# Will this change to a Trainium2 kernel pass its check?

The kernel runs 3 model parts in a row (switch, bloom560, glmedge) on the 8 cores of one Trainium2 chip. It is written with Tile and Bass and kept as a source tree under src/, which a build step joins into one file. The check builds it, runs it in the instruction-level simulator with the race detector on, and compares the outputs with a reference. The source before the change passes.

## The change

~~~diff
--- a/src/bloom560/attention.py
+++ b/src/bloom560/attention.py
@@ -2,6 +2,9 @@
 from src.common.kernel import ACTF, ALU
 PHASES = ((0, 0), (1, 0), (0, 1), (1, 1))
 SLOTS = 4
+V = (slice(0, 128), slice(2, 130))
+OWN = (slice(0, 64), slice(63, 127))
+SUM = (64, 127)
 class Phase:
     def __init__(self, k, x, t):
         self.k, self.x, self.t = k, x, t
@@ -69,16 +72,16 @@
             k.act.wait(nc.tensor, t["sent", self.x - 2])
         k.act.wait(nc.tensor, t["exp", s])
         for i in range(first, 4 * c + 4):
-            out = a.bank(6 + self.x % 2)[:, 65 * (i - 4 * c) : 65 * (i - 4 * c) + 65]
+            out = a.bank(6 + self.x % 2)[:, 128 * (i - 4 * c) : 128 * (i - 4 * c) + 128]
             p = a.pt2[:, s % SLOTS, 128 * (i - first) : 128 * (i - first) + 128]
-            last = nc.tensor.matmul(out, p, a.v2[:, j, self.h, :], start=j == 0 and i == first, stop=i == j, skip_group_check=True)
+            last = nc.tensor.matmul(out, p, a.v2[:, j, V[self.h]], start=j == 0 and i == first, stop=i == j, skip_group_check=True)
         t["mix", s] = t["mixed", self.x] = k.pe(last)
     def finish(self):
         k, a, nc, v, dve, bank = self.k, self.k.a, self.k.nc, self.k.nc.vector, self.k.dve, 6 + self.x % 2
-        out = a.bank(bank)[:, 0:260].rearrange("p (u e) -> p u e", u=4)
+        out = a.bank(bank).rearrange("p (u e) -> p u e", u=4)
         k.pe.wait(v, self.t["mixed", self.x])
-        dve.wait(v, dve(v.reciprocal(a.rec2[:, 0:4], out[:, :, 64])))
-        dve.wait(nc.tensor, dve(v.tensor_tensor(a.nat2[:], out[:, :, 0:64], a.rec2[:, 0:4].unsqueeze(2).broadcast_to([128, 4, 64]), op=ALU.mult)))
+        dve.wait(v, dve(v.reciprocal(a.rec2[:, 0:4], out[:, :, SUM[self.h]])))
+        dve.wait(nc.tensor, dve(v.tensor_tensor(a.nat2[:], out[:, :, OWN[self.h]], a.rec2[:, 0:4].unsqueeze(2).broadcast_to([128, 4, 64]), op=ALU.mult)))
         turned = a.bank(bank, dtype=BF)[0:64, 0:512]
         for u in range(4):
             last = nc.tensor.transpose(turned[:, 128 * u : 128 * u + 128], a.nat2[:, u, :], a.ident[:])
--- a/src/bloom560/plan.py
+++ b/src/bloom560/plan.py
@@ -9,7 +9,7 @@
     **stack(
         A0,
         ("y0b", [768], BF), ("z2", [768], BF), ("z2t", [2, 6, 64], BF), ("qa2", [1024], BF), ("ka2", [1024], BF), ("qb2", [1024], BF), ("kb2", [1024], BF),
-        ("vt2", [1024], BF), ("v2", [8, 2, 65], BF), ("pt2", [4, 512], BF), ("nat2", [4, 64], BF), end=A0 + 22_016,
+        ("vt2", [1024], BF), ("v2", [8, 130], BF), ("pt2", [4, 512], BF), ("nat2", [4, 64], BF), end=A0 + 22_016,
     ),
     **stack(A0 + 22_016, ("zall2_0", [8, 6, 64], BF), ("zall2_1", [8, 6, 64], BF), ("mix2", [8, 128], BF), ("got2", [8, 128], BF)),
     **stack(A0 + 22_016, ("hid2", [32, 128], BF), ("h3t", [8, 128], BF), ("z3", [1024], BF)),
--- a/src/bloom560/prepare.py
+++ b/src/bloom560/prepare.py
@@ -14,7 +14,7 @@
     k.dve.wait(v, tick)
     v.memset(a.ka2[64:66, :], 1.0)
     v.memset(a.kb2[0:2, :], 1.0)
-    k.dve(v.memset(a.v2[:, :, :, 64:65], 1.0))
+    k.dve(v.memset(a.v2[:, :, 64::65], 1.0))
 def alongside(k):
     a, g, v, s, pool, dve, act = k.a, k.nc.gpsimd, k.nc.vector, k.nc.scalar, k.pool, k.dve, k.act
     ints = a.alibi2[:, 1, :].bitcast(a.counti.dtype)
--- a/src/bloom560/qkv.py
+++ b/src/bloom560/qkv.py
@@ -24,6 +24,6 @@
     for i in range(4):
         last = nc.tensor.transpose(vt[:, 128 * i : 128 * i + 128], a.vt2[:, 512 * c + 128 * i : 512 * c + 128 * i + 128], a.ident[:])
     pe.wait(s, pe(last))
-    t["v"] = k.act, k.act(s.copy(a.v2[:, 4 * c : 4 * c + 4, :, 0:64], vt.rearrange("p (i h e) -> p i h e", i=4, h=2)))
+    t["v"] = k.act, k.act(s.copy(a.v2[:, 4 * c : 4 * c + 4, :].rearrange("p i (h e) -> p i h e", h=2)[:, :, :, 0:64], vt.rearrange("p (i h e) -> p i h e", i=4, h=2)))
     return t
 
--- a/src/bloom560/sections.py
+++ b/src/bloom560/sections.py
@@ -1,6 +1,6 @@
 from src.bloom560 import attention, front, load, mlp, outproj, prepare, qkv
 from src.common.norm import LN_EXP
-from src.common.order import section
+from src.common.order import finished, section
 from src.common.warm import warm
 from src.glmedge import front as glm_front
 from src.glmedge import load as glm_load
@@ -11,13 +11,15 @@
         k, "bloom_norm",
         pe="ps comb back_in ident z2 vrows wraw2 ba2 wext2 bx2 zeros",
         act="ps y0b mv2 z2t",
-        dve="ps y0b st2 mv2 z2 z2t cols bias2 qa2 qb2 ka2 kb2 v2",
+        dve="ps y0b st2 mv2 z2 cols bias2 qa2 qb2 ka2 kb2 v2",
     ):
         prepare.biases(k)
         warm(k, 6, 6)
         front.norm(k, *combine.combine(k))
+        finished(k, k.dve, "z2t")
         prepare.pad(k)
 def attend(k):
+    nc = k.nc
     with section(
         k, "bloom_attention",
         pe="ps ident wqkv2 zall2_0 zall2_1 vt2 qa2 qb2 ka2 kb2 cc2 future pt2 v2 nat2 zeros",
@@ -26,11 +28,16 @@
         pool="strip3 odd3",
     ):
         glm_front.constants(k)
-        load.load_up(k, (2, 7))
-        load.load_row_biases(k)
-        load.load_down(k, range(2, 7))
-        warm(k, 3, 30)
-        attention.attention(k, lambda c: qkv.project(k, c))
+        def project(c):
+            ticks = qkv.project(k, c)
+            if c:
+                k.pe.wait(nc.sync, k.pe.n)
+                load.load_up(k, (2, 7))
+                load.load_row_biases(k)
+                load.load_down(k, range(2, 5))
+            return ticks
+        warm(k, 3, 20)
+        attention.attention(k, project)
 def feed(k):
     nc = k.nc
     with section(
@@ -39,7 +46,7 @@
         act="ps mv2 shift2 z3 h3t gm2f bm2f hid2 cols y1b r3",
         dve="ps st2 mv2 shift2 z3 h3t gm2f bm2f y1b junk3 r3 odd3 odd3r odd3h x4own strip3 own3 g3 g3f w3g w3u",
     ):
-        late = load.load_down(k, (7,))
+        late = load.load_down(k, (5, 6, 7))
         gain = glm_load.load_gain(k)
         warm(k, 2, 12)
         ticks = outproj.project(k)
--- a/src/common/exchange.py
+++ b/src/common/exchange.py
@@ -22,16 +22,18 @@
             masks = [get_cc_xor_peer_info(arm.logical ^ r, r, node_id_4=arm.node_id_4).peer_dma_mask for r in range(1, 8)]
             cc.wait_inc(cc.sems[0], sum(mask.bit_count() for mask in masks), acquire=[every])
             store()
-def rows_to_rank0(k, tile, out):
+def rows_to_rank0(k, tile, every, out):
     sync, n = k.nc.sync, tile.shape[1]
-    every = k.nc.dram_tensor(f"{tile.display_name}_all", [8, 128, n], BF)
-    rows = out[:, :].rearrange("(b r j) f -> r b j f", b=4, r=8)
+    through_hbm = every is None
+    every = every if every is not None else k.nc.dram_tensor(f"{tile.display_name}_all", [8, 128, n], BF)
+    rows = out[:, :].rearrange("(b r j) f -> b j r f", b=4, r=8)
     def store():
         for b in range(4):
-            sync.dma_start(out=rows[0, b, :, :], in_=tile[32 * b : 32 * b + 32, :])
-        for r in range(1, 8):
-            sync.dma_start(out=rows[r, :, :, :], in_=every[r, :, :].rearrange("(b j) f -> b j f", b=4))
-    to_rank0(k, tile, every[:, :, :], lambda rank: every[rank, :, :], store)
+            sync.dma_start(out=rows[b, :, 0, :], in_=tile[32 * b : 32 * b + 32, :])
+            part = every[1:, 32 * b : 32 * b + 32, :].rearrange("r j f -> j r f") if through_hbm else every[32 * b : 32 * b + 32, 1:, :]
+            sync.dma_start(out=rows[b, :, 1:, :], in_=part)
+    place = (lambda rank: every[rank, :, :]) if through_hbm else (lambda rank: every[:, rank, :])
+    to_rank0(k, tile, every[:, :, :], place, store)
 def columns_to_rank0(k, tile, every, out):
     n = tile.shape[1]
     def store():
--- a/src/common/order.py
+++ b/src/common/order.py
@@ -13,19 +13,21 @@
             self.seen[engine] = tick
     def reset(self):
         self.n, self.seen = 0, {}
+def finished(k, counter, *names):
+    k.early.setdefault((counter.sem, counter.n), []).extend(getattr(k.a, x)[:] for x in names)
 @contextmanager
 def section(k, name, **uses):
     counters = dict(pe=k.pe, act=k.act, dve=k.dve, pool=k.pool)
     for c in counters.values():
         c.reset()
     k.stream.reset()
-    done = {}
+    k.early, done = {}, {}
     with k.tc.tile_critical(name=name, done=done):
         yield
         for which, names in uses.items():
             c = counters[which]
             assert c.n, (name, which)
             done.setdefault((c.sem, c.n), []).extend(getattr(k.a, x)[:] for x in names.split())
-        for key, tensors in k.stream.done.items():
+        for key, tensors in (*k.early.items(), *k.stream.done.items()):
             done.setdefault(key, []).extend(tensors)
 
--- a/src/glmedge/plan.py
+++ b/src/glmedge/plan.py
@@ -3,7 +3,7 @@
     **stack(WO2, ("w3g", [2, 8, 768], BF), ("w3u", [2, 8, 768], BF), end=A0 + 22_016),
     **stack(WU2, ("wd3", [6, 2048], BF)),
     **stack(A0 + 22_016, ("part3", [8, 256], BF), ("parts3", [8, 256], BF)),
-    **stack(WU2 + 24_576, ("y2all", [8, 256], BF)),
+    **stack(WU2 + 24_576, ("y2all", [8, 256], BF), ("y1all", [8, 1024], BF)),
     **stack(A0 + 30_208, ("hid3", [6, 128], BF), ("gate3", [768], F32), ("y2b", [256], BF), ("junk3", [512], BF), ("x4own", [8, 16], BF), end=A0 + 38_400),
     **stack(A0 + 45_088, ("x4", [8, 8, 16], BF)),
     **stack(
--- a/src/schedule.py
+++ b/src/schedule.py
@@ -14,12 +14,12 @@
         exchange(k, [(a.back_in[:], a.back[:])], rearrange=ROWS, sizes=dict(j=16))
         bloom.begin(k)
         exchange(k, [(out[:], a.z2t[:, c, :, :]) for c, out in enumerate((a.zall2_0, a.zall2_1))], repeat="R p k t -> S p R k t")
-        rows_to_rank0(k, a.y0b, k.outs[0])
         bloom.attend(k)
         exchange(k, [(a.got2[:], a.mix2[:])], rearrange=HEADS)
+        rows_to_rank0(k, a.y0b, None, k.outs[0])
         bloom.feed(k)
         exchange(k, [(a.x4[:], a.x4own[:])], repeat="R p k m -> S p R k m")
-        rows_to_rank0(k, a.y1b, k.outs[1])
+        rows_to_rank0(k, a.y1b, a.y1all, k.outs[1])
         glm.feed(k)
         exchange(k, [(a.parts3[:], a.part3[:])], rearrange="R p S f -> S p R f")
         glm.finish(k)
--- a/src/switch/experts.py
+++ b/src/switch/experts.py
@@ -22,9 +22,9 @@
     for c, tick in ready:
         c.wait(nc.tensor, tick)
     for m in range(FT):
-        out, cols = a.bank(5 + m % 2), slice(128 * m, 128 * m + 128)
-        if m >= 2:
-            dve.wait(nc.tensor, ticks[m - 2])
+        out, cols = a.bank((5, 6, 2, 3)[m % 4]), slice(128 * m, 128 * m + 128)
+        if m >= 4:
+            dve.wait(nc.tensor, ticks[m - 4])
         chain(nc, out[:, 0:SLOTS], ((a.w_e_gate[:, t, cols], a.hc[:, t, :]) for t in range(KT)))
         tick = pe(chain(nc, out[:, 256 : 256 + SLOTS], ((a.w_e_up[:, t, cols], a.hc[:, t, :]) for t in range(KT))))
         pe.wait(s, tick)
~~~

## Review

The diff's hunk in src/switch/experts.py lets the gate and up products rotate over banks 5, 6, 2 and 3 with a wait four tiles back, where it was banks 5 and 6 with a wait two back. Which banks do the later loops and the neighbours of this function use, and which waits guard their first writes?

~~~text
$ cat -n src/switch/experts.py | sed -n '1,75p'
1	from src.common.kernel import ACTF, ALU, chain
2	from src.switch.config import FT, KT, SLOTS
3	from src.switch.outproj import WIDE
4	def compaction(k):
5	    nc, a, pe = k.nc, k.a, k.pe
6	    ticks = []
7	    for bank, tiles in ((2, (0, 1)), (3, (2, 3)), (4, (4,)), (7, (5,))):
8	        outs = {t: a.bank(bank)[:, 256 * (t % 2) : 256 * (t % 2) + SLOTS] for t in tiles}
9	        for t in tiles:
10	            last = chain(nc, outs[t], ((a.sent_in[:, h, t::KT], a.compact[:, h, 0:SLOTS]) for h in range(2)))
11	        on_act = bank in (2, 4)
12	        eng, c = (nc.scalar, k.act) if on_act else (nc.vector, k.dve)
13	        pe.wait(eng, pe(last))
14	        for t in tiles:
15	            scale = a.gm1f[:, t : t + 1]
16	            ins = nc.scalar.activation(a.hc[:, t, :], outs[t], ACTF.Copy, scale=scale) if on_act else nc.vector.tensor_scalar_mul(a.hc[:, t, :], outs[t], scale)
17	            ticks.append((c, c(ins)))
18	    return ticks
19	def gate_up(k, ready, aside):
20	    nc, a, pe, dve, v, s = k.nc, k.a, k.pe, k.dve, k.nc.vector, k.nc.scalar
21	    ticks = []
22	    for c, tick in ready:
23	        c.wait(nc.tensor, tick)
24	    for m in range(FT):
25	        out, cols = a.bank(5 + m % 2), slice(128 * m, 128 * m + 128)
26	        if m >= 2:
27	            dve.wait(nc.tensor, ticks[m - 2])
28	        chain(nc, out[:, 0:SLOTS], ((a.w_e_gate[:, t, cols], a.hc[:, t, :]) for t in range(KT)))
29	        tick = pe(chain(nc, out[:, 256 : 256 + SLOTS], ((a.w_e_up[:, t, cols], a.hc[:, t, :]) for t in range(KT))))
30	        pe.wait(s, tick)
31	        if m >= 2:
32	            dve.wait(s, ticks[m - 2])
33	        k.act.wait(v, k.act(s.activation(a.relu1[:, m % 2, :], out[:, 0:SLOTS], ACTF.Relu)))
34	        ticks.append(dve(v.tensor_tensor(a.hid1[:, m, 0:SLOTS], a.relu1[:, m % 2, :], out[:, 256 : 256 + SLOTS], op=ALU.mult)))
35	        next(aside, None)
36	    return ticks
37	def down(k, hid, zeros):
38	    nc, a, pe = k.nc, k.a, k.pe
39	    k.pool.wait(nc.tensor, zeros)
40	    done = []
41	    for (lo, hi), low, high in zip(WIDE, (2, 3), (4, 7)):
42	        first, second = a.bank(low)[:, 0 : hi - lo], a.bank(high)[:, 0 : hi - lo]
43	        for m in range(FT):
44	            k.dve.wait(nc.tensor, hid[m])
45	            last = nc.tensor.matmul(first, a.hid1[:, m, 0:128], a.w_e_down[:, m, lo:hi], start=m == 0, stop=m == FT - 1)
46	        pe.wait(nc.scalar, pe(last))
47	        done.append((k.act, k.act(nc.scalar.copy(a.eo[:, 0, lo:hi], first))))
48	        for m in range(FT):
49	            part = second[64 * (m % 2) : 64 * (m % 2) + 64, :]
50	            last = nc.tensor.matmul(part, a.hid1[:, m, 128:192], a.w_e_down[:, m, lo:hi], start=m < 2, stop=m >= FT - 2)
51	        pe.wait(nc.vector, pe(last))
52	        done.append((k.dve, k.dve(nc.vector.tensor_copy(a.eo[:, 1, lo:hi], second))))
53	    return done
54	def expand(k, hid, done):
55	    nc, a, pe, dve = k.nc, k.a, k.pe, k.dve
56	    dve.wait(nc.tensor, hid[FT - 1])
57	    for (lo, hi), ready, banks in zip(WIDE, (done[:2], done[2:]), ((5, 6), (3, 3))):
58	        for c, tick in ready:
59	            c.wait(nc.tensor, tick)
60	        for h in range(2):
61	            out = a.bank(banks[h])[:, (hi - lo) * h * (lo > 0) : (hi - lo) * (h * (lo > 0) + 1)]
62	            last = chain(nc, out, ((a.expand[:, s, h, :], a.eo[:, s, lo:hi]) for s in range(2)))
63	            if lo == 0:
64	                eng, c, copy = (nc.vector, dve, nc.vector.tensor_copy) if h else (nc.scalar, k.act, nc.scalar.copy)
65	                pe.wait(eng, pe(last))
66	                c(copy(a.back[:, h, lo:hi], out))
67	        if lo:
68	            pe.wait(nc.scalar, pe(last))
69	            k.act(nc.scalar.copy(a.back[:, :, lo:hi], a.bank(3).rearrange("p (h f) -> p h f", h=2)))
~~~

src/switch/experts.py showed that down (lines 39 to 45) opens bank 2 after waits on zeros and hid[0], while the changed gate_up now fills banks 2 and 3, and compaction used 2, 3, 4 and 7. Following FT, gate_up and down from these lines: what is FT, who calls them, and do both run in one section?

~~~text
$ grep -rnE '\bFT\b *=|FT, |gate_up|experts\.|\baside\b|switch/experts|zeros =|expand\(' src
src/bloom560/config.py:2:KT, KIN, FT = D // 128, DIN // 128, F // 128
src/bloom560/sections.py:47:        loaded = glm_load.load_gate_up(k) | {"g": gain}
src/bloom560/mlp.py:1:from src.bloom560.config import FT, KT
src/switch/experts.py:2:from src.switch.config import FT, KT, SLOTS
src/switch/experts.py:19:def gate_up(k, ready, aside):
src/switch/experts.py:35:        next(aside, None)
src/switch/experts.py:54:def expand(k, hid, done):
src/switch/config.py:3:FT = F // 128
src/switch/sections.py:22:            zeros = k.pool(nc.gpsimd.memset(tile[:], 0.0))
src/switch/sections.py:91:        tail = k.pool(nc.gpsimd.memset(a.hid1[:, :, experts.SLOTS :], 0.0))
src/switch/sections.py:93:        ready = experts.compaction(k)
src/switch/sections.py:96:        aside = prepare.alongside(k)
src/switch/sections.py:97:        hid = experts.gate_up(k, ready, aside)
src/switch/sections.py:100:        for _ in aside:
src/switch/sections.py:102:        experts.expand(k, hid, experts.down(k, hid, tail))
src/glmedge/config.py:2:KT, FT = R // 128, F // 128
src/glmedge/sections.py:13:        mlp.down(k, mlp.gate_up(k))
src/glmedge/mlp.py:2:from src.glmedge.config import FT, KT
src/glmedge/mlp.py:18:def gate_up(k):
src/glmedge/load.py:4:def load_gate_up(k):
~~~

The grep showed gate_up at line 97 and down at line 102 of src/switch/sections.py, and FT = F // 128 in src/switch/config.py line 3 without the value of F. What does the section do on the tensor engine between those two lines, and what does it wait for before line 97?

~~~text
$ cat -n src/switch/sections.py | sed -n '60,104p'
60	        nc.vector.wait_ge(*got_m)
61	        k.dve(nc.vector.tensor_copy(a.gm1f[:], a.gm1[:]))
62	        v0 = qkv.project_v(k, 0, folded_v, r0, ones, ready[6])
63	        v1 = qkv.project_v(k, 1, folded_v, r1, ones, ready[7])
64	        read = route.read_counts(k, route.count(k, masked, v0))
65	        started = route.starts(k, read)
66	        route.sender(k, read)
67	        route.receiver(k, started)
68	        ready = [(k.dve, read), (k.act, v1), (k.pool, late)]
69	        attention.attention(k, {"ready": ready, "zeros": zeros, "bias": got_b})
70	def dispatch(k):
71	    a = k.a
72	    with section(
73	        k, "switch_dispatch",
74	        pe="ps ident selg compact xo got1 wo1 sel h1 rhl zeros",
75	        act="ps junk_s rr sent",
76	        dve="ps comb expand ncmax cnt flag h1 rr rhl sent",
77	    ):
78	        route.turn(k)
79	        route.overflow(k)
80	        warm(k, 6, 12)
81	        outproj.select(k, outproj.project(k))
82	def expert(k):
83	    nc, a = k.nc, k.a
84	    with section(
85	        k, "switch_experts",
86	        pe="ps sent_in compact hc w_e_gate w_e_up hid1 w_e_down expand eo zeros",
87	        act="ps gm1f hc relu1 eo back wraw2 ga2f wqkv2",
88	        dve="ps gm1f hc relu1 hid1 eo back alibi2 slope2 slr2 counti ga2 gx2 gm2 bm2 ga2f gx2f gm2f bm2f wqkv2 wext2",
89	        pool="hid1 alibi2 counti",
90	    ):
91	        tail = k.pool(nc.gpsimd.memset(a.hid1[:, :, experts.SLOTS :], 0.0))
92	        warm(k, 5, 12)
93	        ready = experts.compaction(k)
94	        k.pe.wait(nc.sync, k.pe.n)
95	        bloom_load.load_up(k, range(3, 7))
96	        aside = prepare.alongside(k)
97	        hid = experts.gate_up(k, ready, aside)
98	        k.pe.wait(nc.sync, k.pe.n)
99	        bloom_load.load_down(k, range(2))
100	        for _ in aside:
101	            pass
102	        experts.expand(k, hid, experts.down(k, hid, tail))
~~~

The grep left the value of F in src/switch/config.py unprinted, and the last tile that falls in bank 2 or 3 depends on it. What are F and FT, which fix the number of tiles?

~~~text
$ cat -n src/switch/config.py | sed -n '1,12p'
1	T, D, F, E = 1024, 768, 1536, 8
2	KT = D // 128
3	FT = F // 128
4	EPS = 1e-6
5	SLOTS = 176
6	WINDOW = 32
~~~

F is 1536, so FT is 12 and tiles m = 10 and m = 11 fall in banks 2 and 3; at m = 11 the tensor engine waits for ticks[7]. The section makes the prepare.alongside generator at line 96, and lines 100 to 101 run what is left of it before down. Following the diff's src/common/order.py and k.dve.wait: how does a counter's wait act, and what does section order at its ends?

~~~text
$ cat -n src/common/order.py | sed -n '1,40p'
1	from contextlib import contextmanager
2	class Counter:
3	    def __init__(self, tc, name, engine):
4	        self.sem, self.engine, self.n = tc.alloc_semaphore(name), engine, 0
5	        self.seen = {}
6	    def __call__(self, ins, by=1):
7	        ins.then_inc(self.sem, by)
8	        self.n += by
9	        return self.n
10	    def wait(self, engine, tick):
11	        if tick > self.seen.get(engine, 0):
12	            engine.wait_ge(self.sem, tick)
13	            self.seen[engine] = tick
14	    def reset(self):
15	        self.n, self.seen = 0, {}
16	@contextmanager
17	def section(k, name, **uses):
18	    counters = dict(pe=k.pe, act=k.act, dve=k.dve, pool=k.pool)
19	    for c in counters.values():
20	        c.reset()
21	    k.stream.reset()
22	    done = {}
23	    with k.tc.tile_critical(name=name, done=done):
24	        yield
25	        for which, names in uses.items():
26	            c = counters[which]
27	            assert c.n, (name, which)
28	            done.setdefault((c.sem, c.n), []).extend(getattr(k.a, x)[:] for x in names.split())
29	        for key, tensors in k.stream.done.items():
30	            done.setdefault(key, []).extend(tensors)
~~~

order.py lines 10 to 13 showed that a wait is emitted just when its tick passes the highest one already awaited by that engine, and lines 23 to 28 tie the named tensors to each counter's final count. Following prepare.alongside from sections.py line 96: does any line of src/bloom560 or src/switch make the tensor engine wait between lines 97 and 102?

~~~text
$ grep -rnE 'wait\((nc|k\.nc)\.tensor|def alongside|import .*prepare|yield|WIDE =' src
src/bloom560/sections.py:1:from src.bloom560 import attention, front, load, mlp, outproj, prepare, qkv
src/bloom560/mlp.py:11:            act.wait(nc.tensor, ticks[g - 4])
src/bloom560/mlp.py:15:                    ready[t][0].wait(nc.tensor, ready[t][1])
src/bloom560/mlp.py:29:            k.act.wait(nc.tensor, ticks[m // 4])
src/bloom560/front.py:15:    dve.wait(nc.tensor, dve(v.tensor_scalar(a.z2[:], a.y0b[:], a.mv2[:, 0:1], a.mv2[:, 1:2], op0=ALU.subtract, op1=ALU.mult)))
src/bloom560/outproj.py:33:    dve.wait(nc.tensor, first)
src/bloom560/outproj.py:34:    act.wait(nc.tensor, second)
src/bloom560/attention.py:37:        k.dve.wait(nc.tensor, self.t["terms", self.x])
src/bloom560/attention.py:53:            k.act.wait(nc.tensor, t["rows", self.x])
src/bloom560/attention.py:55:            k.act.wait(nc.tensor, t["exp", s - 2])
src/bloom560/attention.py:69:            k.act.wait(nc.tensor, t["sent", self.x - 2])
src/bloom560/attention.py:70:        k.act.wait(nc.tensor, t["exp", s])
src/bloom560/attention.py:81:        dve.wait(nc.tensor, dve(v.tensor_tensor(a.nat2[:], out[:, :, 0:64], a.rec2[:, 0:4].unsqueeze(2).broadcast_to([128, 4, 64]), op=ALU.mult)))
src/bloom560/attention.py:113:            counter.wait(nc.tensor, tick)
src/bloom560/prepare.py:18:def alongside(k):
src/bloom560/prepare.py:23:    yield
src/bloom560/prepare.py:28:    yield
src/bloom560/prepare.py:47:        yield
src/bloom560/prepare.py:52:    dve.wait(nc.tensor, cols)
src/bloom560/qkv.py:22:    k.act.wait(nc.tensor, vt_tick)
src/switch/experts.py:23:        c.wait(nc.tensor, tick)
src/switch/experts.py:27:            dve.wait(nc.tensor, ticks[m - 2])
src/switch/experts.py:39:    k.pool.wait(nc.tensor, zeros)
src/switch/experts.py:44:            k.dve.wait(nc.tensor, hid[m])
src/switch/experts.py:56:    dve.wait(nc.tensor, hid[FT - 1])
src/switch/experts.py:59:            c.wait(nc.tensor, tick)
src/switch/sections.py:2:from src.bloom560 import prepare
src/switch/sections.py:40:        k.pool.wait(nc.tensor, early)
src/switch/route.py:19:    k.dve.wait(nc.tensor, masked)
src/switch/route.py:20:    k.act.wait(nc.tensor, free)
src/switch/route.py:35:    k.dve.wait(nc.tensor, read)
src/switch/front.py:14:        ready[i - 4][0].wait(nc.tensor, ready[i - 4][1])
src/switch/front.py:38:    pool.wait(nc.tensor, terms)
src/switch/outproj.py:5:WIDE = ((0, 512), (512, 768))
src/switch/outproj.py:31:        dve.wait(nc.tensor, tick)
src/switch/outproj.py:37:    dve.wait(nc.tensor, dve(v.tensor_tensor(a.rhl[:, 1:2], a.rr[:, 0:1], a.rhl[:, 0:1], op=ALU.subtract)))
src/switch/attention.py:12:            k.dve.wait(nc.tensor, self.t["max", n - 2])
src/switch/attention.py:35:        k.act.wait(nc.tensor, self.t["exp", n])
src/switch/attention.py:38:            c.wait(nc.tensor, tick)
src/switch/attention.py:54:        c.wait(nc.tensor, tick)
(54 lines in all)
~~~

The grep showed one tensor wait in src/bloom560/prepare.py, at line 52 after three yields of alongside, and none other in that file; WIDE gives banks 2 and 3 widths of 512 and 256. Is line 52 inside alongside, so that it covers ticks[10] before down, and does alongside queue vector work between the tiles?

~~~text
$ cat -n src/bloom560/prepare.py | sed -n '1,62p'
1	from src.bloom560.config import BIG, KIN
2	from src.common import columns
3	from src.common.arena import BF
4	from src.common.kernel import ACTF, ALU
5	def zero(k):
6	    a, g = k.a, k.nc.gpsimd
7	    for tile in (a.gx2, a.bx2):
8	        g.memset(tile[:], 0.0)
9	    return k.pool(g.memset(a.wext2[:, :, 4:6, :], 0.0))
10	def pad(k):
11	    a, v = k.a, k.nc.vector
12	    for tile, rows in ((a.qa2, slice(64, 128)), (a.qb2, slice(0, 64)), (a.ka2, slice(64, 128)), (a.kb2, slice(0, 64))):
13	        tick = k.dve(v.memset(tile[rows, :], 0.0))
14	    k.dve.wait(v, tick)
15	    v.memset(a.ka2[64:66, :], 1.0)
16	    v.memset(a.kb2[0:2, :], 1.0)
17	    k.dve(v.memset(a.v2[:, :, :, 64:65], 1.0))
18	def alongside(k):
19	    a, g, v, s, pool, dve, act = k.a, k.nc.gpsimd, k.nc.vector, k.nc.scalar, k.pool, k.dve, k.act
20	    ints = a.alibi2[:, 1, :].bitcast(a.counti.dtype)
21	    pool.wait(v, pool(g.iota(ints, pattern=[[1, 1024]], base=-896, channel_multiplier=-1)))
22	    dve.wait(v, dve(v.tensor_scalar_mul(a.alibi2[:, 0, :], ints, a.slope2[:, 0:1])))
23	    yield
24	    scaled = dve(v.tensor_scalar_mul(a.alibi2[:, 1, :], ints, a.slope2[:, 1:2]))
25	    pool.wait(v, pool(g.iota(a.counti[:, 0:8], pattern=[[128, 8]], base=0, channel_multiplier=1)))
26	    for h in range(2):
27	        v.tensor_scalar_mul(a.slr2[:, h, :], a.counti[:, 0:8], a.slope2[:, h : h + 1])
28	    yield
29	    dve.wait(g, scaled)
30	    for h in range(2):
31	        out = a.alibi2[:, h, :]
32	        last = g.affine_select(out=out, in_=out, pattern=[[-1, 1024]], compare_op=ALU.is_ge, fill=-BIG, base=896, channel_multiplier=1)
33	    pool(last)
34	    for f, b in ((a.ga2f, a.ga2), (a.gx2f, a.gx2), (a.gm2f, a.gm2)):
35	        v.tensor_copy(f[:], b[:])
36	    cast = dve(v.tensor_copy(a.bm2f[:], a.bm2[:]))
37	    dve.wait(s, cast)
38	    dve.wait(v, cast)
39	    scaled = None
40	    for t in range(KIN + 1):
41	        if scaled is not None:
42	            act.wait(v, scaled)
43	            out = a.wqkv2[0:43, t - 1, :, :]
44	            dve(v.scalar_tensor_tensor(out, a.wext2[0:43, :, t - 1, :], a.gx2f[0:43, t - 1 : t], out, op0=ALU.mult, op1=ALU.add))
45	        if t < KIN:
46	            scaled = act(s.activation(a.wqkv2[:, t, :, :], a.wraw2[:, :, t, :], ACTF.Copy, scale=a.ga2f[:, t : t + 1]))
47	        yield
48	def biases(k):
49	    nc, a, v, pe, dve = k.nc, k.a, k.nc.vector, k.pe, k.dve
50	    pe.wait(v, pe(columns.turn(k, a.bank(7))))
51	    cols = dve(v.tensor_copy(a.cols[:], a.bank(7).bitcast(BF)[:, 0 : columns.NT]))
52	    dve.wait(nc.tensor, cols)
53	    for m in range(3):
54	        out = a.bank(7)[:, m : m + 1]
55	        for t in range(KIN):
56	            nc.tensor.matmul(out, a.wraw2[:, m, t, :], a.ba2[:, t : t + 1], start=t == 0, stop=False)
57	        for t in range(KIN):
58	            last = nc.tensor.matmul(out, a.wext2[0:43, m, t, :], a.bx2[0:43, t : t + 1], start=False, stop=t == KIN - 1)
59	    pe.wait(v, pe(last))
60	    dve.wait(v, cols)
61	    at = columns.AT["bloom560_b_q"]
62	    dve.wait(v, dve(v.tensor_tensor(a.bias2[:, 0:3], a.bank(7)[:, 0:3], a.cols[:, at : at + 3], op=ALU.add)))
~~~

Line 52 lies in biases, so alongside puts no wait on the tensor engine, yet lines 20 to 46 add vector and scalar work between tiles. From m = 11 to down's first bank 2 matmul, ticks[7] is the highest vector tick awaited. Does the race detector cover PSUM?

~~~text
$ grep -rnE 'race_detect|[Rr]ace [Dd]etect|data race|vector clock|happens.before|RaceD' lib/concourse
(library or docs, not printed)
~~~

The grep pointed to lib/concourse/race_detector.pyi, with the class RaceDetector at line 112, but those lines did not show how a PSUM conflict is judged. What does the stub say of that class?

~~~text
$ cat -n lib/concourse/race_detector.pyi | sed -n '100,179p'
(library or docs, not printed)
~~~

The other hazard is y1all, [8, 1024] bfloat16 (16,384 bytes a partition) after y2all at WU2 + 24,576. Following WU2 and A0 from the diff's src/glmedge/plan.py: which stacks lie over that span in the plan files, and how are their offsets set?

~~~text
$ grep -rnE 'WU2|WO2|WD2|A0 =|"(y0b|y1b|v2|w_up2|wd3|y2all)"|load_down\(|stack\(A0 \+ 22|def bank|bank = ' src
src/bloom560/sections.py:31:        load.load_down(k, range(2, 7))
src/bloom560/sections.py:42:        late = load.load_down(k, (7,))
src/bloom560/sections.py:52:        glm_load.load_down(k)
src/bloom560/mlp.py:9:        bank = a.bank(3 + g % 4)
src/bloom560/plan.py:1:from src.common.arena import A0, BF, F32, W0, WD2, WO2, WQ2, WU2, stack
src/bloom560/plan.py:3:    **{f"wd2_{c}": (WD2 + 8192 * c, [4, 1024], BF) for c in range(8)},
src/bloom560/plan.py:4:    **{f"wu2_{c}": (WU2 + 8192 * c, [4096], BF) for c in range(8)},
src/bloom560/plan.py:5:    **stack(WO2, ("wo2", [8, 1024], BF)),
src/bloom560/plan.py:7:    **stack(WU2 + 16_384, ("wext2", [3, 6, 128], BF), end=WU2 + 21_504),
src/bloom560/plan.py:8:    **stack(W0 + 57_344, ("alibi2", [2, 1024], F32), end=WU2),
src/bloom560/plan.py:11:        ("y0b", [768], BF), ("z2", [768], BF), ("z2t", [2, 6, 64], BF), ("qa2", [1024], BF), ("ka2", [1024], BF), ("qb2", [1024], BF), ("kb2", [1024], BF),
src/bloom560/plan.py:12:        ("vt2", [1024], BF), ("v2", [8, 2, 65], BF), ("pt2", [4, 512], BF), ("nat2", [4, 64], BF), end=A0 + 22_016,
src/bloom560/plan.py:14:    **stack(A0 + 22_016, ("zall2_0", [8, 6, 64], BF), ("zall2_1", [8, 6, 64], BF), ("mix2", [8, 128], BF), ("got2", [8, 128], BF)),
src/bloom560/plan.py:15:    **stack(A0 + 22_016, ("hid2", [32, 128], BF), ("h3t", [8, 128], BF), ("z3", [1024], BF)),
src/bloom560/plan.py:16:    **stack(A0 + 38_944, ("y1b", [1024], BF), ("brow2", [2, 1024], BF), end=A0 + 45_088),
src/bloom560/attention.py:77:        k, a, nc, v, dve, bank = self.k, self.k.a, self.k.nc, self.k.nc.vector, self.k.dve, 6 + self.x % 2
src/bloom560/load.py:30:def load_down(k, chunks):
src/bloom560/qkv.py:10:        bank = a.bank(m)
src/switch/sections.py:99:        bloom_load.load_down(k, range(2))
src/switch/route.py:58:    bank = a.bank(7, dtype=BF)
src/switch/plan.py:1:from src.common.arena import A0, BF, F32, I32, WD2, WU2, stack
src/switch/plan.py:3:E0 = WD2
src/switch/plan.py:4:N0 = WU2 + 37_376
src/switch/plan.py:6:    **stack(E0, ("w_e_gate", [6, 1536], BF), ("w_e_up", [6, 1536], BF), ("w_e_down", [12, 768], BF), end=WU2),
src/switch/plan.py:7:    **stack(N0, ("w_raw", [3, 6, 192], BF), ("w_qkv", [6, 3, 128], BF), ("wo1", [8, 768], BF), end=WU2 + 65_536),
src/switch/plan.py:8:    **stack(WU2 + 28_672, ("xo", [768], BF)),
src/switch/plan.py:9:    **stack(WU2 + 30_720, ("bias_a", [1920], BF), ("bias_b", [1408], BF), end=N0),
src/switch/plan.py:11:    **stack(WU2 + 24_576, ("rb1", [1024], F32)),
src/switch/plan.py:19:    **stack(WU2 + 21_504, ("junk_v", [768], BF), ("junk_s", [768], BF)),
src/switch/plan.py:31:    WU2 + 61_184,
src/switch/plan.py:37:    ("rank", [8], F32), ("val", [2, 2], F32), ("nrow", [2], F32), ("nrowb", [2], BF), ("cnt", [64], F32), ("selg", [2, 128], BF), ("ncmax", [12], F32), ("flag", [2], I32), end=WU2 + 65_536,
src/common/arena.py:6:WD2, WU2, WO2, WQ2 = 0, 65_536, 131_072, 147_456
src/common/arena.py:7:A0 = 158_208
src/common/arena.py:26:    def bank(self, b, n=1, dtype=F32):
src/glmedge/plan.py:1:from src.common.arena import A0, BF, F32, WO2, WU2, stack
src/glmedge/plan.py:3:    **stack(WO2, ("w3g", [2, 8, 768], BF), ("w3u", [2, 8, 768], BF), end=A0 + 22_016),
src/glmedge/plan.py:4:    **stack(WU2, ("wd3", [6, 2048], BF)),
src/glmedge/plan.py:5:    **stack(A0 + 22_016, ("part3", [8, 256], BF), ("parts3", [8, 256], BF)),
src/glmedge/plan.py:6:    **stack(WU2 + 24_576, ("y2all", [8, 256], BF)),
src/glmedge/load.py:10:def load_down(k):
~~~

The grep put y1all at WU2 + 28,672 to WU2 + 45,056, inside wu2_3 to wu2_5, and showed y0b at A0 under w3u, whose stack ends at A0 + 22,016; the offsets come from src/common/arena.py. Does its bank function give all users of a bank one address, and does the arena tie overlapping tiles together?

~~~text
$ cat -n src/common/arena.py | sed -n '1,45p'
1	from concourse import mybir
2	BF, F32, I32 = mybir.dt.bfloat16, mybir.dt.float32, mybir.dt.int32
3	SIZE = {BF: 2, F32: 4, I32: 4}
4	BYTES = 210_944
5	W0 = 0
6	WD2, WU2, WO2, WQ2 = 0, 65_536, 131_072, 147_456
7	A0 = 158_208
8	C0 = 206_848
9	def nbytes(free, dtype):
10	    n = SIZE[dtype]
11	    for x in free:
12	        n *= x
13	    return n
14	class Arena:
15	    def __init__(self, tc, *plans):
16	        nc = tc.nc
17	        nc.alloc_sbuf_tensor("arena", [128, BYTES], mybir.dt.uint8)
18	        base = nc.sbuf_base - BYTES
19	        self.plan = {}
20	        for plan in plans:
21	            for name, (offset, free, dtype) in plan.items():
22	                assert name not in self.plan and offset % 32 == 0 and offset + nbytes(free, dtype) <= BYTES, name
23	                self.plan[name] = (offset, free, dtype)
24	                setattr(self, name, nc.alloc_sbuf_tensor_at(name, [128, *free], dtype, offset=base + offset))
25	        self.ps = nc.alloc_psum_tensor("ps", [128, 4096], F32)
26	    def bank(self, b, n=1, dtype=F32):
27	        view = self.ps[:, 512 * b : 512 * (b + n)]
28	        return view if dtype == F32 else view.bitcast(dtype)
29	def stack(base, *items, end=BYTES):
30	    plan, at = {}, base
31	    for name, free, dtype in items:
32	        plan[name] = (at, free, dtype)
33	        at += -(-nbytes(free, dtype) // 32) * 32
34	    assert at <= end, (items[-1][0], at, end)
35	    return plan
~~~

arena.py lines 25 to 28 showed one PSUM tensor ps, bank b at columns 512b to 512b + 511, so gate_up and down share bytes. Do the docs say that unordered PSUM reads and writes across engines count as a race?

~~~text
$ grep -rnE '([Rr]ace|RaceCondition).*(PSUM|psum|bank|engine|semaphore)|(PSUM|psum).*[Rr]ace' docs
(library or docs, not printed)
~~~

The docs grep answered yes: by line 206 of docs/trainium-docs/memories/02-psum.md the simulator's race detector raises an error when two engines access the same PSUM bank and the same quadrant with nothing ordering them, at whatever bytes. Bank 2 at down's start is thus decisive. The lines read did not settle whether the overlaps of y0b and y1all with other tiles are ordered, the moved loads or the finished z2t. Does the check report the bank 2 conflict?

## Verdict

1. The change moves gate_up from banks 5 and 6 to 5, 6, 2, 3. FT = 1536 // 128 = 12, so m = 10 fills bank 2 and m = 11 fills bank 3.
2. At entry, experts.py lines 22 to 23 wait for the compaction ticks that cover banks 2 and 3, which closes the first reuse. relu1 keeps its two-back wait (lines 31 to 32).
3. At exit, down opens bank 2 after waits for zeros and hid[0]. Before, gate_up did not touch bank 2, so this sufficed.
4. Now m = 11 has made the tensor engine wait for ticks[7], so hid[0] adds no wait (order.py line 11). zeros is a memset traced before gate_up. alongside (prepare.py lines 18 to 47) has no tensor wait, and sections.py line 98 makes sync wait, not the tensor engine. The scalar Relu and the vector multiply of m = 10 read bank 2; the first wait that covers them, hid[10], comes after the m = 0 matmul has written it.
5. By that page the detector reports accesses of two engines to the same bank and quadrant that nothing orders, so this likely fires. Bank 3 is safe: the first pass of down waits for hid[11] before bank 3 is opened.
6. v2 keeps 130 columns; OWN and SUM pick the right ones, by the diff. Still open: y0b's later store, y1all's span over wu2_3 to wu2_5, the moved loads and finished z2t; a refusal there is likely less probable than step 4.

Forecast: data race.

## The check

~~~text
tile_stack_switch_bloom560_glmedge.py: 38 modules, 1495 lines
E   concourse.bass_interp.WorkerRaceCondition: Worker process crashed during simulation: 1 (exit code 1), 2 (exit code 1), 3 (exit code 1), 4 (exit code 1), 5 (exit code 1), 6 (exit code 1), 7 (exit code 1), 8 (exit code 1)
E   Worker 1 raised bass_rust.PsumBankConflict: PSUM bank conflict (core 0): PE WRITE(ps) and the earlier DVE READ(ps) both use PSUM bank 2, partitions 0-31, and nothing orders them: the earlier instruction is DVE instruction #127 and engine PE is only synchronized with DVE instructions through #122. Two engines may not access one 2048-byte PSUM bank within the same 32-partition quadrant at the same time, reads included and whether or not their bytes overlap (here partitions 0-127 on DVE and 0-127 on PE): the bank is one single-ported RAM per partition and the hardware does not arbitrate. On trn2 the NEFF runs to completion and NRT reports TRAINIUM_NC_ERROR_TYPE_PSUM_COLLISION (NRT_EXEC_COMPLETED_WITH_ERR, code 1004), a colliding read can return corrupted data and a colliding Activation or DVE write is mostly dropped; measured for every pairing of a PE write, an Activation read or write and a DVE read or write in one block, clean across quadrants and across banks. Order the two with a semaphore wait, or put them on different banks. (neuron-cc's scheduler fences such pairs, in a pass 
E   Prior Instruction I-1530 : DVE TensorTensor wait:S[act]>=62 out=[dt.bfloat16@timed_kernel/hid1_140_set+1920:[[2304, 128], [1, 176]]] in=[dt.float32@timed_kernel/relu1_143_set:[[352, 128], [1, 176]], dt.float32@ps_set+1280:[[4096, 128], [1, 176]]] op=AluOpType.mult  update:S[dve]++1 layer=timed_kernel
E   Current Instruction I-1553 :  PE Matmult wait:S[load9]>=32 out=[dt.float32@ps_set+1024:[[4096, 128], [1, 512]]] in=[dt.bfloat16@timed_kernel/w_e_down_109_set:[[9216, 128], [1, 512]], dt.bfloat16@timed_kernel/hid1_140_set:[[2304, 128], [1, 128]]] start_tensor_calc=True stop_tensor_calc=False tile_size=(128, 128) tile_position=(0, 0)  layer=timed_kernel
E   Prior READ AP: PhysicalAccessPattern(ap=[[4096, 128], [1, 176]], offset=1280, dtype=dt.float32, dynamic_ap_info=None, memref='ps', memsetref='ps_set', shape_register=None, bass_ap=None)
E   Current WRITE AP: PhysicalAccessPattern(ap=[[4096, 128], [1, 512]], offset=1024, dtype=dt.float32, dynamic_ap_info=None, memref='ps', memsetref='ps_set', shape_register=None, bass_ap=None)
E   Prior Instruction Traceback:
E     File "test_sim_stack_switch_bloom560_glmedge.py", line 1161, in test_tile_stack_switch_bloom560_glmedge
E       _rtest()
E     File "test_sim_stack_switch_bloom560_glmedge.py", line 867, in test_tile_stack_switch_bloom560_glmedge
E       _ret = tile_stack_switch_bloom560_glmedge_kernel(tc, ins, outs)
E     File "src/main.py:29, in tile_stack_switch_bloom560_glmedge_kernel
E       schedule__run(k)
E     File "src/schedule.py:13, in schedule__run
E       switch_sections__expert(k)
E     File "src/switch/sections.py:97, in switch_sections__expert
E       hid = switch_experts__gate_up(k, ready, aside)
E     File "src/switch/experts.py:34, in switch_experts__gate_up
E       ticks.append(dve(v.tensor_tensor(a.hid1[:, m, 0:switch_config__SLOTS], a.relu1[:, m % 2, :], out[:, 256 : 256 + switch_config__SLOTS], op=common_kernel__ALU.mult)))
E   Current Instruction Traceback:
E     File "test_sim_stack_switch_bloom560_glmedge.py", line 1161, in test_tile_stack_switch_bloom560_glmedge
E       _rtest()
E     File "test_sim_stack_switch_bloom560_glmedge.py", line 867, in test_tile_stack_switch_bloom560_glmedge
E       _ret = tile_stack_switch_bloom560_glmedge_kernel(tc, ins, outs)
E     File "src/main.py:29, in tile_stack_switch_bloom560_glmedge_kernel
E       schedule__run(k)
E     File "src/schedule.py:13, in schedule__run
E       switch_sections__expert(k)
E     File "src/switch/sections.py:102, in switch_sections__expert
E       switch_experts__expand(k, hid, switch_experts__down(k, hid, tail))
E     File "src/switch/experts.py:45, in switch_experts__down
E       last = nc.tensor.matmul(first, a.hid1[:, m, 0:128], a.w_e_down[:, m, lo:hi], start=m == 0, stop=m == switch_config__FT - 1)
E   (The other workers' errors are in this exception's `raised`, and on stderr.)
1 failed
~~~

## Finding the cause

The check gave PsumBankConflict on bank 2: the matmul of experts.py line 45 against the line 34 vector read, so the conflict is reported. A cure could open down on banks 4 and 7 instead. Following a.bank from experts.py: who else in src/switch names those banks?

~~~text
$ grep -rnE 'bank\(|banks|def warm|\bps\b' src
src/bloom560/sections.py:12:        pe="ps comb back_in ident z2 vrows wraw2 ba2 wext2 bx2 zeros",
src/bloom560/sections.py:13:        act="ps y0b mv2 z2t",
src/bloom560/sections.py:14:        dve="ps y0b st2 mv2 z2 cols bias2 qa2 qb2 ka2 kb2 v2",
src/bloom560/sections.py:25:        pe="ps ident wqkv2 zall2_0 zall2_1 vt2 qa2 qb2 ka2 kb2 cc2 future pt2 v2 nat2 zeros",
src/bloom560/sections.py:26:        act="ps bias2 qa2 ka2 qb2 vt2 v2 slr2 pt2 mix2",
src/bloom560/sections.py:27:        dve="ps bias2 qb2 kb2 alibi2 negm2 slr2 cc2 rec2 nat2",
src/bloom560/sections.py:45:        pe="ps zeros ones brow2 ident y0b got2 wo2 z3 h3t hid2 y1b odd3h " + " ".join(f"wu2_{i} wd2_{i}" for i in range(8)),
src/bloom560/sections.py:46:        act="ps mv2 shift2 z3 h3t gm2f bm2f hid2 cols y1b r3",
src/bloom560/sections.py:47:        dve="ps st2 mv2 shift2 z3 h3t gm2f bm2f y1b junk3 r3 odd3 odd3r odd3h x4own strip3 own3 g3 g3f w3g w3u",
src/bloom560/mlp.py:9:        bank = a.bank(3 + g % 4)
src/bloom560/mlp.py:33:            last = nc.tensor.matmul(a.ps[:, lo:hi], a.hid2[:, m, :], w[:, m % 4, lo:hi], start=False, stop=m == FT - 1, skip_group_check=True)
src/bloom560/front.py:17:        zt = a.bank(2 + i, dtype=BF)[:, 0:384]
src/bloom560/outproj.py:6:    return k.nc.tensor.matmul(k.a.ps[:, lo : lo + 512], k.a.ones[0:1, :], k.a.brow2[0:1, i, lo : lo + 512], start=start, stop=False, skip_group_check=True)
src/bloom560/outproj.py:12:        nc.tensor.matmul(a.ps[:, lo:hi], a.ident[:], a.y0b[:, at : at + hi - lo], start=False, stop=False, skip_group_check=True)
src/bloom560/outproj.py:16:            last = nc.tensor.matmul(a.ps[:, lo:hi], a.got2[:, r, :], a.wo2[:, r, lo:hi], start=False, stop=r == 7, skip_group_check=True)
src/bloom560/outproj.py:23:        last = v.bn_stats(out=a.st2[:, i, :], in_=a.ps[:, lo:hi])
src/bloom560/outproj.py:30:    first = dve(v.tensor_scalar(a.z3[:, 0:512], a.ps[:, 0:512], a.mv2[:, 0:1], a.mv2[:, 1:2], op0=ALU.subtract, op1=ALU.mult))
src/bloom560/outproj.py:32:    second = act(s.activation(a.z3[:, 512:1024], a.ps[:, 512:1024], ACTF.Identity, bias=a.shift2[:], scale=a.mv2[:, 1:2]))
src/bloom560/outproj.py:37:        zt = a.bank(bank, dtype=BF)
src/bloom560/attention.py:20:        return s, self.k.a.bank(2 * (s % 2), 2)
src/bloom560/attention.py:59:        out, diagonal = a.bank(4 + s % 2)[:, 0:n], 128 * j >= 512 * c
src/bloom560/attention.py:75:            out = a.bank(6 + self.x % 2)[:, 128 * (i - 4 * c) : 128 * (i - 4 * c) + 128]
src/bloom560/attention.py:81:        out = a.bank(bank).rearrange("p (u e) -> p u e", u=4)
src/bloom560/attention.py:85:        turned = a.bank(bank, dtype=BF)[0:64, 0:512]
src/bloom560/prepare.py:50:    pe.wait(v, pe(columns.turn(k, a.bank(7))))
src/bloom560/prepare.py:51:    cols = dve(v.tensor_copy(a.cols[:], a.bank(7).bitcast(BF)[:, 0 : columns.NT]))
src/bloom560/prepare.py:54:        out = a.bank(7)[:, m : m + 1]
src/bloom560/prepare.py:62:    dve.wait(v, dve(v.tensor_tensor(a.bias2[:, 0:3], a.bank(7)[:, 0:3], a.cols[:, at : at + 3], op=ALU.add)))
src/bloom560/qkv.py:10:        bank = a.bank(m)
src/bloom560/qkv.py:23:    vt = a.bank(3, dtype=BF)[:, 0:512]
src/switch/experts.py:8:        outs = {t: a.bank(bank)[:, 256 * (t % 2) : 256 * (t % 2) + SLOTS] for t in tiles}
src/switch/experts.py:25:        out, cols = a.bank((5, 6, 2, 3)[m % 4]), slice(128 * m, 128 * m + 128)
src/switch/experts.py:42:        first, second = a.bank(low)[:, 0 : hi - lo], a.bank(high)[:, 0 : hi - lo]
src/switch/experts.py:57:    for (lo, hi), ready, banks in zip(WIDE, (done[:2], done[2:]), ((5, 6), (3, 3))):
src/switch/experts.py:61:            out = a.bank(banks[h])[:, (hi - lo) * h * (lo > 0) : (hi - lo) * (h * (lo > 0) + 1)]
src/switch/experts.py:69:            k.act(nc.scalar.copy(a.back[:, :, lo:hi], a.bank(3).rearrange("p (h f) -> p h f", h=2)))
src/switch/sections.py:12:        pe="ps ident x1all h1t r1h r1l w_qkv mown mexp mall ones below blocks nrowb qa1 qb1 k1 p1 pt1 v1 nat1 flip",
src/switch/sections.py:13:        act="ps x1all junk_s r1 rb1 h1t w_qkv w_raw ga1f v1 s1 negm1 p1 pt1",
src/switch/sections.py:14:        dve="ps ga1 gm1 ga1f gm1f x1all junk_v r1 rb1 h1t w_qkv w_raw k1 qa1 qb1 gown gall mown mall mine mexp rank nrow nrowb cnt row16 "
src/switch/sections.py:74:        pe="ps ident selg compact xo got1 wo1 sel h1 rhl zeros",
(106 lines in all)
~~~

In src/switch/experts.py banks 4 and 7 enter through compaction's list (line 7) and down's zip (line 41), as the listing at the start of the review shows; the grep's output was cut at 40 of 106 lines, so other files' lists are incomplete. With down's first openings on banks 4 and 7, which compaction's ready ticks cover, does the check get past the bank 2 conflict, and what does it report after it?

PsumBankConflict names a PE write and an earlier DVE read of PSUM bank 2: the matmul of experts.py line 45 in down's first pass and the tensor_tensor of line 34 in gate_up. The changed line 25 puts m = 10 in bank 2 and m = 11 in bank 3 (FT = 12). At m = 11 the tensor engine has awaited ticks[7]; then down opens bank 2 with hid[0], which adds no wait. The message says PE is synchronized with DVE through #122, while the read is #127. hid[10] is awaited after that write. Banks 4 and 7, last used by compaction, are free by lines 22 to 23; opening the passes there leaves banks 2 and 3 to the second loops, which follow the wait for hid[11].

~~~diff
--- a/src/switch/experts.py
+++ b/src/switch/experts.py
@@ -38,7 +38,7 @@
     nc, a, pe = k.nc, k.a, k.pe
     k.pool.wait(nc.tensor, zeros)
     done = []
-    for (lo, hi), low, high in zip(WIDE, (2, 3), (4, 7)):
+    for (lo, hi), low, high in zip(WIDE, (4, 7), (2, 3)):
         first, second = a.bank(low)[:, 0 : hi - lo], a.bank(high)[:, 0 : hi - lo]
         for m in range(FT):
             k.dve.wait(nc.tensor, hid[m])
~~~

The conflict on bank 2 should go away: the first writes to banks 4 and 7 follow the compaction waits, and the second loops write banks 2 and 3 after hid[11]. expand still waits for both copies before bank 3. The check likely passes, though the moved y0b store and y1all were not closed.

~~~text
tile_stack_switch_bloom560_glmedge.py: 38 modules, 1495 lines
Relative error of output 0 in the simulator: 4.050e-03
Relative error of output 1 in the simulator: 6.750e-03
Relative error of output 2 in the simulator: 8.001e-03
1 passed
~~~

## Why

In src/switch/experts.py the changed gate_up puts tile m = 10 in PSUM bank 2, and down's first matmul writes that bank again. At m = 11 the tensor engine waits for ticks[7]; hid[0] adds no wait, and hid[10] is awaited after that write. The vector multiply of line 34, which reads bank 2, was thus unordered with the matmul of line 45. The check raised PsumBankConflict on these two: PE was synchronized with DVE through #122, the read was #127. With only down's zip altered, so that its first loops use banks 4 and 7 and its second loops 2 and 3, the check passed.

In these runs, down's first write to a bank held where the tensor engine had already awaited ticks covering that bank's last readers, and failed where its waits stopped at an earlier tile's tick.

Read before the verdict: src/switch/experts.py:1-75, src/switch/sections.py:60-104, src/switch/config.py:1-12, src/common/order.py:1-40, src/bloom560/prepare.py:1-62, lib/concourse/race_detector.pyi:100-179, src/common/arena.py:1-45.
